# Will this change to a Trainium2 kernel pass its check?

The kernel runs 3 model parts in a row (stable3, qwenmoe, mobilellm) on the 8 cores of one Trainium2 chip. It is written with Tile and Bass and kept as a source tree under src/, which a build step joins into one file. The check builds it, runs it in the instruction-level simulator with the race detector on, and compares the outputs with a reference. The source before the change passes.

## The change

~~~diff
--- a/src/qwenmoe/config.py
+++ b/src/qwenmoe/config.py
@@ -2,7 +2,8 @@
 J = D // 128
 ROUTED, F = 3, 704 // 2
 EXPERTS = ROUTED + 1
-ROWS = [128, 128, 96]
+ROWS = [112, 112, 128]
+STARTS = [0, 112, 224]
 NEXT_T, NEXT = 48, 1152
 A = NEXT // 128
 B = J - A
--- a/src/qwenmoe/gateup.py
+++ b/src/qwenmoe/gateup.py
@@ -1,6 +1,6 @@
 from src.common import glu
 from src.common.matmul import accumulate
-from src.qwenmoe.config import J, ROUTED, ROWS
+from src.qwenmoe.config import J, ROUTED, ROWS, STARTS
 from src.qwenmoe.plan import HALF
 def start(cx):
     cx.q_hid, cx.q_turn, cx.q_gu = cx.arena.sb("q.hid"), 0, {}
@@ -10,13 +10,13 @@
     for j in range(J):
         w = cx.stream[f"q.{name}{e}{j // HALF}"]
         accumulate(cx, [
-            (bank[:rows, c], w[:, j % HALF, 128 * c : 128 * c + rows], cx.q_xg[:, j], j == 0 and c == 0, j == J - 1)
+            (bank[:rows, c], w[:, j % HALF, STARTS[c] : STARTS[c] + rows], cx.q_xg[:, j], j == 0 and c == 0, j == J - 1)
             for c, rows in enumerate(ROWS)
         ])
     cx.stream.retire(f"q.{name}{e}0", f"q.{name}{e}1")
 def unit(cx, e):
     tmp = cx.arena.sb(f"q.tmp{e % 2}")
-    spans = ((slice(0, 2), 128), (slice(2, 3), 96))
+    spans = ((slice(0, 2), ROWS[0]), (slice(2, 3), ROWS[2]))
     for span, rows in spans:
         glu.gate(cx, tmp[:rows, span], cx.q_gu["gate"][:rows, span], cx.q_r[:rows, ROUTED])
     for span, rows in spans:
--- a/src/qwenmoe/plan.py
+++ b/src/qwenmoe/plan.py
@@ -1,7 +1,7 @@
 from src.common.base import BF, CORES, F32, Bank, Buf
 from src.common.exchange import Route
 from src.common.stream import Load, pieces
-from src.qwenmoe.config import A, D, EXPERTS, F, J, ROUTED, ROWS, T
+from src.qwenmoe.config import A, D, EXPERTS, F, J, ROUTED, ROWS, STARTS, T
 BUFFERS = [
     Buf("q.gates", (ROUTED,), BF, "setup", "prepare", T),
     Buf("q.g", (J,), BF, "setup", "q.norm"),
@@ -40,12 +40,12 @@
                 def source(ins, name=name, e=e, half=half):
                     w = ins[f"qwenmoe_w_{name}"][e] if e < ROUTED else ins[f"qwenmoe_w_s{name[0]}"][:, :]
                     return w.rearrange("(p j) f -> p j f", j=J)[:, HALF * half : HALF * (half + 1)]
-                yield Load(f"q.{name}{e}{half}", (HALF, F), pieces(128, HALF, 4, source))
+                yield Load(f"q.{name}{e}{half}", (HALF, F), pieces(128, HALF, HALF if e > 1 else HALF // 2, source))
 def down_loads():
     for e in range(EXPERTS):
         for c, rows in enumerate(ROWS):
             def source(ins, e=e, c=c, rows=rows):
                 w = ins["qwenmoe_w_down"][e] if e < ROUTED else ins["qwenmoe_w_sd"][:, :]
-                return w[128 * c : 128 * c + rows, :]
+                return w[STARTS[c] : STARTS[c] + rows, :]
             yield Load(f"q.down{e}{c}", (D,), pieces(rows, D, D, source))
 
--- a/src/schedule.py
+++ b/src/schedule.py
@@ -35,7 +35,7 @@
     yield from m_plan.value_loads()
     yield from m_plan.out_loads()
     yield from m_plan.mlp_loads()
-HOLDS = {"q.gate10": "x1.slots", "q.up10": "x1"}
+HOLDS = {}
 def start_stream(cx):
     every = list(loads())
     for load in every:
--- a/src/stable3/output.py
+++ b/src/stable3/output.py
@@ -21,11 +21,12 @@
 def rows(cx):
     nc = cx.nc
     cx.y0 = cx.arena.sb("s.y")
-    for q in range(4):
-        bank = cx.arena.ps(f"s.rows{4 + q % 2}")
+    for half in range(2):
+        bank, p = cx.arena.ps(f"s.rows{4 + half}"), slice(64 * half, 64 * half + 64)
         for j in range(A):
-            nc.tensor.matmul(bank[:, j::A], cx.x1[:, j], cx.eye[:, 32 * q : 32 * (q + 1)], start=True, stop=True)
-        (nc.scalar.copy if q % 2 else nc.vector.tensor_copy)(cx.y0[:, 512 * q : 512 * (q + 1)], bank[:])
+            nc.tensor.transpose(bank[:, j], cx.x1[p, j], cx.eye[p, p])
+        out = cx.y0[:, 1024 * half : 1024 * (half + 1)].rearrange("t (p j) -> t p j", j=A)
+        (nc.scalar.copy if half else nc.vector.tensor_copy)(out, bank[:].rearrange("t j p -> t p j"))
 def rest_rows(cx):
     bank = cx.arena.ps("s.rest")
     for j in range(B):
--- a/src/stable3/plan.py
+++ b/src/stable3/plan.py
@@ -38,8 +38,8 @@
     Bank("s.yb", 0, (4, T)),
     Bank("x1.sum", 3, (192,)),
     Bank("x1b.sum", 3, (48,)),
-    Bank("s.rows4", 4, (512,), F32, T),
-    Bank("s.rows5", 5, (512,), F32, T),
+    Bank("s.rows4", 4, (A, 64), BF, T),
+    Bank("s.rows5", 5, (A, 64), BF, T),
     Bank("s.rest", 7, (B, 128), BF, T),
 ]
 def gate_up_loads():
@@ -47,7 +47,7 @@
         for name in ("gate", "up"):
             def source(ins, name=name, k=k):
                 return ins[f"stable3_w_{name}"][:, :].rearrange("(p k) f -> p k f", k=K)[:, k : k + STEP]
-            yield Load(f"s.{name}{k}", (STEP, F), pieces(128, STEP, 2, source))
+            yield Load(f"s.{name}{k}", (STEP, F), pieces(128, STEP, STEP, source))
 def down_loads():
     for c in range(CHUNKS):
         rows = 128 if c < FULL else REST
~~~

## Review

The change drops both HOLDS entries, repartitions the qwenmoe rows, widens DMA pieces and rewrites the stable3 output rows as transposes. How does src/schedule.py use HOLDS, and in what order do loads and phases run?

~~~text
$ cat -n src/schedule.py | sed -n '1,80p'
1	from contextlib import ExitStack
2	from functools import partial
3	from src.common import consts, tables
4	from src.common.arena import Arena
5	from src.common.exchange import Exchange
6	from src.common.stream import Stream
7	from src.common.warm import warm
8	from src.mobilellm import attend as m_attend
9	from src.mobilellm import mlp as m_mlp
10	from src.mobilellm import oproj as m_oproj
11	from src.mobilellm import output as m_output
12	from src.mobilellm import plan as m_plan
13	from src.mobilellm import prepare as m_prepare
14	from src.mobilellm import qkv as m_qkv
15	from src.qwenmoe import down as q_down
16	from src.qwenmoe import gateup as q_gateup
17	from src.qwenmoe import norm as q_norm
18	from src.qwenmoe import output as q_output
19	from src.qwenmoe import plan as q_plan
20	from src.stable3 import down as s_down
21	from src.stable3 import gateup as s_gateup
22	from src.stable3 import norm as s_norm
23	from src.stable3 import output as s_output
24	from src.stable3 import plan as s_plan
25	class Context:
26	    def __init__(self, tc, ins, outs):
27	        self.tc, self.nc, self.ins, self.outs = tc, tc.nc, ins, outs
28	def loads():
29	    yield from s_plan.gate_up_loads()
30	    yield from s_plan.down_loads()
31	    yield from q_plan.gate_up_loads()
32	    yield from q_plan.down_loads()
33	    yield from m_plan.key_loads()
34	    yield from m_plan.qkv_loads()
35	    yield from m_plan.value_loads()
36	    yield from m_plan.out_loads()
37	    yield from m_plan.mlp_loads()
38	HOLDS = {"q.gate10": "x1.slots", "q.up10": "x1"}
39	def start_stream(cx):
40	    every = list(loads())
41	    for load in every:
42	        load.hold = HOLDS.get(load.name)
43	    cx.stream = Stream(cx, every)
44	def open_exchange(cx):
45	    cx.exchange = Exchange(cx, cx.stack, ROUTES)
46	ROUTES = [*s_plan.ROUTES, *q_plan.ROUTES, *m_plan.ROUTES]
47	BUFFERS = [*consts.BUFFERS, *s_plan.BUFFERS, *q_plan.BUFFERS, *m_plan.BUFFERS, *(r.buffer() for r in ROUTES)]
48	BANKS = [*consts.BANKS, *s_plan.BANKS, *q_plan.BANKS, *m_plan.BANKS]
49	SCHEDULE = (
50	    ("setup", tables.log_exp, open_exchange, s_norm.load, q_norm.load, consts.setup, start_stream, partial(warm, count=80)),
51	    ("s.norm", s_norm.norm, tables.silu, m_prepare.load, consts.identify),
52	    ("s.gateup", s_gateup.gateup),
53	    ("prepare", s_norm.residual, q_norm.prepare, m_prepare.gains, m_prepare.rope_matrix, m_prepare.picks, tables.log_exp),
54	    ("s.down", s_down.down),
55	    ("x1", s_output.share),
56	    ("q.norm", q_norm.norm, q_gateup.start, partial(q_gateup.matmuls, name="gate", e=0)),
57	    ("q.factors", q_norm.factors, tables.silu),
58	    ("q.gateup0", partial(q_gateup.matmuls, name="up", e=0), partial(q_gateup.unit, e=0)),
59	    ("x1b", s_output.share_rest),
60	    ("q.gateup1", partial(q_gateup.expert, e=1)),
61	    ("q.gateup2", partial(q_gateup.expert, e=2)),
62	    ("s.out", s_output.rows),
63	    ("q.gateup3", partial(q_gateup.expert, e=3), tables.log_exp),
64	    ("q.down", q_down.down),
65	    ("x2", q_output.share),
66	    ("q.keep", q_down.keep, q_output.send_rest),
67	    ("m.keys", m_prepare.keys),
68	    ("x2.take", q_output.take),
69	    ("m.qkv", m_qkv.tokens, m_qkv.project),
70	    ("m.rotate", m_qkv.rotate),
71	    ("m.scores", m_attend.scores),
72	    ("m.newvals", m_qkv.new_values),
73	    ("m.softmax", m_attend.softmax_rows),
74	    ("m.weights", m_attend.weights),
75	    ("m.values", m_attend.values),
76	    ("m.oproj", m_oproj.oproj),
77	    ("x3", m_oproj.share),
78	    ("y1.sum", q_output.sum_rest),
79	    ("x3.take", m_oproj.take),
80	    ("m.mlp", m_mlp.norm, tables.silu, m_output.own, m_mlp.gateup, m_mlp.down),
~~~

src/schedule.py line 6 imports Stream from src/common/stream.py. How does it place loads, split pieces and wait before overwriting memory, and what does a hold do there?

~~~text
$ cat -n src/common/stream.py | sed -n '1,54p'
1	from src.common.arena import RING
2	from src.common.base import BF
3	from src.common.order import after
4	IN_FLIGHT = 5
5	class Load:
6	    def __init__(self, name, shape, pieces):
7	        self.name, self.shape, self.pieces, self.hold = name, tuple(shape), list(pieces), None
8	    @property
9	    def bytes(self):
10	        n = 2
11	        for d in self.shape:
12	            n *= d
13	        return -(-n // 32) * 32
14	def pieces(rows, total, step, source):
15	    for i in range(0, total, step):
16	        cut = slice(i, min(i + step, total))
17	        yield 0, rows, lambda t, cut=cut: t[:, cut], lambda ins, cut=cut: source(ins)[:, cut]
18	class Stream:
19	    def __init__(self, cx, loads):
20	        self.cx, self.loads, self.tiles = cx, loads, {}
21	        self.sems = [cx.tc.alloc_semaphore(f"stream{i}") for i in range(IN_FLIGHT)]
22	        self.next, self.live, self.head = 0, [], 0
23	        self.advance()
24	    def fits(self, start, size):
25	        return all(start + size <= a or b <= start for a, b, _ in self.live)
26	    def advance(self):
27	        while self.next < len(self.loads):
28	            load = self.loads[self.next]
29	            if load.hold and load.hold not in self.cx.exchange.arrivals:
30	                return
31	            start = self.head if self.head + load.bytes <= RING else 0
32	            if not self.fits(start, load.bytes):
33	                return
34	            self.live.append((start, start + load.bytes, load.name))
35	            self.head = start + load.bytes
36	            self.tiles[load.name] = self.issue(load, start)
37	            self.next += 1
38	    def issue(self, load, start):
39	        cx, sem = self.cx, self.sems[self.next % IN_FLIGHT]
40	        tile = cx.arena.ring(load.name, load.shape, BF, start)
41	        with cx.tc.tile_critical(done={(sem, 16 * len(load.pieces)): [tile]}, name=f"load {load.name}") as section:
42	            for lo, hi, view, source in load.pieces:
43	                cx.nc.sync.dma_start(out=view(tile[lo:hi]), in_=source(cx.ins)).then_inc(sem, 16)
44	        if load.hold:
45	            after(cx, section, cx.exchange.arrivals[load.hold], "the exchange has the DMA engines to itself")
46	        return tile
47	    def __getitem__(self, name):
48	        assert name in self.tiles, f"{name} is not loaded yet; live: {[n for _, _, n in self.live]}"
49	        return self.tiles[name]
50	    def retire(self, *names):
51	        for name in names:
52	            del self.tiles[name]
53	        self.live = [x for x in self.live if x[2] not in names]
54	        self.advance()
~~~

src/schedule.py line 42 feeds HOLDS into each load, and lines 49 to 80 give the phase order as far as m.mlp. What does the stable3 output produce in cx.y0 before it is rewritten?

~~~text
$ cat -n src/stable3/output.py | sed -n '1,34p'
1	from concourse import bass
2	from src.common.exchange import fold
3	from src.stable3.config import A, B, NEXT, T
4	def share(cx):
5	    nc, a = cx.nc, cx.arena
6	    slots = cx.exchange.send("x1.slots", cx.s_part[:].rearrange("p (R j) t -> p R (j t)", R=8))
7	    bank, mine = a.ps("x1.sum"), a.sb("x1.mine")
8	    fold(cx, bank[:], slots)
9	    nc.vector.tensor_add(mine[:], bank[:], cx.s_ownT[:].rearrange("p j t -> p (j t)"))
10	    cx.x1 = cx.exchange.send("x1", mine[:])[:].rearrange("p R (j t) -> p (R j) t", t=T)
11	    partb = a.sb("s.partb")
12	    nc.scalar.copy(partb[:], cx.s_rest[:])
13	    cx.x1b_slots = cx.exchange.send("x1b.slots", partb[:].rearrange("p j (h t) -> p (j h) t", h=2))
14	def share_rest(cx):
15	    nc, a = cx.nc, cx.arena
16	    bank, mine = a.ps("x1b.sum"), a.sb("x1b.mine")
17	    fold(cx, bank[:], cx.x1b_slots)
18	    own = cx.s_restT[:, bass.ds(cx.dve_id, 1)].rearrange("p c t -> p (c t)")
19	    nc.vector.tensor_add(mine[:], bank[:], own)
20	    cx.x1b = cx.exchange.send("x1b", mine[:])[:].rearrange("p (j h) t -> p j (h t)", h=2)
21	def rows(cx):
22	    nc = cx.nc
23	    cx.y0 = cx.arena.sb("s.y")
24	    for q in range(4):
25	        bank = cx.arena.ps(f"s.rows{4 + q % 2}")
26	        for j in range(A):
27	            nc.tensor.matmul(bank[:, j::A], cx.x1[:, j], cx.eye[:, 32 * q : 32 * (q + 1)], start=True, stop=True)
28	        (nc.scalar.copy if q % 2 else nc.vector.tensor_copy)(cx.y0[:, 512 * q : 512 * (q + 1)], bank[:])
29	def rest_rows(cx):
30	    bank = cx.arena.ps("s.rest")
31	    for j in range(B):
32	        cx.nc.tensor.transpose(bank[:, j], cx.x1b[:, j], cx.eye[:])
33	    cx.nc.vector.tensor_copy(cx.y0[:, NEXT:].rearrange("t (j p) -> t j p", p=128), bank[:])
34	    cx.nc.sync.dma_start(out=cx.outs[0][:, :], in_=cx.y0[:])
~~~

What banks, types and loads does the stable3 plan declare around the changed lines?

~~~text
$ cat -n src/stable3/plan.py | sed -n '1,56p'
1	from src.common.base import BF, F32, Bank, Buf
2	from src.common.exchange import Route
3	from src.common.stream import Load, pieces
4	from src.stable3.config import A, B, CHUNKS, D, F, FULL, K, REST, STEP, T
5	BUFFERS = [
6	    Buf("s.x", (D,), BF, "setup", "prepare", T),
7	    Buf("s.xn", (D,), BF, "s.norm", "s.norm", T),
8	    Buf("s.stats", (5, 6), F32, "s.norm", "s.norm", T),
9	    Buf("s.moments", (4,), F32, "s.norm", "s.norm", T),
10	    Buf("s.gb", (2, K), BF, "setup", "s.norm"),
11	    Buf("s.gbf", (2, K), F32, "s.norm", "s.norm"),
12	    Buf("s.own", (2, 128), BF, "prepare", "prepare", T),
13	    Buf("s.ownT", (2, T), BF, "prepare", "x1"),
14	    Buf("s.restT", (2 * B, T // 2), BF, "prepare", "x1b"),
15	    Buf("s.hT", (K, T), BF, "s.norm", "s.gateup"),
16	    Buf("s.tmp", (CHUNKS, T), F32, "s.gateup", "s.gateup"),
17	    Buf("s.hid", (CHUNKS, T), BF, "s.gateup", "s.down"),
18	    Buf("s.part", (A, T), BF, "s.down", "x1"),
19	    Buf("x1.mine", (192,), BF, "x1", "x1"),
20	    Buf("s.partb", (B, T), BF, "x1", "q.gateup0"),
21	    Buf("x1b.mine", (48,), BF, "x1b", "s.out"),
22	    Buf("s.y", (D,), BF, "s.out", "y1.rows", T),
23	]
24	ROUTES = [Route("x1.slots", "scatter", 192), Route("x1", "gather", 192), Route("x1b.slots", "scatter", 48), Route("x1b", "gather", 48)]
25	BANKS = [
26	    Bank("s.tr6", 6, (10, T), BF),
27	    Bank("s.tr7", 7, (10, T), BF),
28	    Bank("s.ownT", 4, (2, T), BF),
29	    Bank("s.restT", 5, (B, T), BF),
30	    Bank("s.gate0", 0, (4, T)),
31	    Bank("s.gate1", 1, (3, T)),
32	    Bank("s.up0", 2, (4, T)),
33	    Bank("s.up1", 3, (3, T)),
34	    Bank("s.y0", 4, (4, T)),
35	    Bank("s.y1", 5, (4, T)),
36	    Bank("s.y2", 6, (4, T)),
37	    Bank("s.y3", 7, (4, T)),
38	    Bank("s.yb", 0, (4, T)),
39	    Bank("x1.sum", 3, (192,)),
40	    Bank("x1b.sum", 3, (48,)),
41	    Bank("s.rows4", 4, (512,), F32, T),
42	    Bank("s.rows5", 5, (512,), F32, T),
43	    Bank("s.rest", 7, (B, 128), BF, T),
44	]
45	def gate_up_loads():
46	    for k in range(0, K, STEP):
47	        for name in ("gate", "up"):
48	            def source(ins, name=name, k=k):
49	                return ins[f"stable3_w_{name}"][:, :].rearrange("(p k) f -> p k f", k=K)[:, k : k + STEP]
50	            yield Load(f"s.{name}{k}", (STEP, F), pieces(128, STEP, 2, source))
51	def down_loads():
52	    for c in range(CHUNKS):
53	        rows = 128 if c < FULL else REST
54	        def source(ins, c=c, rows=rows):
55	            return ins["stable3_w_down"][128 * c : 128 * c + rows, :]
56	        yield Load(f"s.down{c}", (D,), pieces(rows, D, D, source))
~~~

src/stable3/plan.py lines 45 to 56 use K, STEP, CHUNKS, FULL and REST without values. What does src/stable3/config.py set for them and for A, B and NEXT?

~~~text
$ grep -rnE . src/stable3/config.py
1:T, D, EPS = 96, 2560, 1e-06
2:K = D // 128
3:F = 6912 // 8
4:FULL, REST = divmod(F, 128)
5:CHUNKS = FULL + 1
6:ROWS = [128] * FULL + [REST]
7:NEXT = 2048
8:A, B = NEXT // 128, (D - NEXT) // 128
9:STEP = 4
10:ALL = ("core_a", "core_b", "hbm")
11:SPEC = {
12:    "stable3_w_gate": (None, ALL),
13:    "stable3_w_up": (None, ALL),
14:    "stable3_w_down": (ALL, None),
15:}
~~~

src/qwenmoe/gateup.py is changed in its weight slice and spans. How do its unit and expert functions read banks and write q.hid, and when does each load retire?

~~~text
$ cat -n src/qwenmoe/gateup.py | sed -n '1,27p'
1	from src.common import glu
2	from src.common.matmul import accumulate
3	from src.qwenmoe.config import J, ROUTED, ROWS
4	from src.qwenmoe.plan import HALF
5	def start(cx):
6	    cx.q_hid, cx.q_turn, cx.q_gu = cx.arena.sb("q.hid"), 0, {}
7	def matmuls(cx, name, e):
8	    bank = cx.q_gu[name] = cx.arena.ps(f"q.gu{cx.q_turn % 3}")
9	    cx.q_turn += 1
10	    for j in range(J):
11	        w = cx.stream[f"q.{name}{e}{j // HALF}"]
12	        accumulate(cx, [
13	            (bank[:rows, c], w[:, j % HALF, 128 * c : 128 * c + rows], cx.q_xg[:, j], j == 0 and c == 0, j == J - 1)
14	            for c, rows in enumerate(ROWS)
15	        ])
16	    cx.stream.retire(f"q.{name}{e}0", f"q.{name}{e}1")
17	def unit(cx, e):
18	    tmp = cx.arena.sb(f"q.tmp{e % 2}")
19	    spans = ((slice(0, 2), 128), (slice(2, 3), 96))
20	    for span, rows in spans:
21	        glu.gate(cx, tmp[:rows, span], cx.q_gu["gate"][:rows, span], cx.q_r[:rows, ROUTED])
22	    for span, rows in spans:
23	        glu.up(cx, cx.q_hid[:rows, e, span], tmp[:rows, span], cx.q_gu["up"][:rows, span], cx.q_r[:rows, e])
24	def expert(cx, e):
25	    matmuls(cx, "gate", e)
26	    matmuls(cx, "up", e)
27	    unit(cx, e)
~~~

src/qwenmoe/gateup.py line 13 sets the start flag for j 0 and c 0 alone, whose output now spans 112 partitions while c 2 spans 128. What do the docs say of start and PSUM flags?

~~~text
$ grep -rnE 'start=True|start=False|start flag|has_written|pending.?zero|accumulat(e|ion) (flag|group)' docs
(library or docs, not printed)
~~~

The docs search pointed to 02-psum.md 124 to 173 for the zero region. 02-psum.md says that start clears a bank's written bits, not its data, over each 32-partition quadrant written. How does the flag treat 112 started rows before 128?

~~~text
$ cat -n docs/trainium-docs/memories/02-psum.md | sed -n '124,174p'
(library or docs, not printed)
~~~

02-psum.md lines 127 and 166 count whole quadrants, so 112 started rows clear the bank's bits on all 128 partitions. Does src/stable3/gateup.py retire a load before its last read, now that loads may follow at once?

~~~text
$ cat -n src/stable3/gateup.py | sed -n '1,22p'
1	from src.common import glu
2	from src.common.matmul import accumulate
3	from src.stable3.config import K, ROWS, STEP
4	def gateup(cx):
5	    a, hT = cx.arena, cx.s_hT
6	    banks = {name: (a.ps(f"s.{name}0"), a.ps(f"s.{name}1")) for name in ("gate", "up")}
7	    for k0 in range(0, K, STEP):
8	        for name in ("gate", "up"):
9	            w = cx.stream[f"s.{name}{k0}"]
10	            for k in range(k0, k0 + STEP):
11	                accumulate(cx, [
12	                    (banks[name][c // 4][:rows, c % 4], w[:, k - k0, 128 * c : 128 * c + rows], hT[:, k], k == 0 and c % 4 == 0, k == K - 1)
13	                    for c, rows in enumerate(ROWS)
14	                ])
15	            cx.stream.retire(f"s.{name}{k0}")
16	    tmp, hid = a.sb("s.tmp"), a.sb("s.hid")
17	    for b, span in ((0, slice(0, 4)), (1, slice(4, 6)), (1, slice(6, 7))):
18	        rows = 96 if span.start == 6 else 128
19	        part = slice(span.start - 4 * b, span.stop - 4 * b)
20	        glu.gate(cx, tmp[:rows, span], banks["gate"][b][:rows, part])
21	        glu.up(cx, hid[:rows, span], tmp[:rows, span], banks["up"][b][:rows, part])
22	    cx.s_hid = hid
~~~

In the down projection, does src/stable3/down.py retire each s.down load after its last read?

~~~text
$ cat -n src/stable3/down.py | sed -n '1,22p'
1	from src.common.evac import spread
2	from src.common.matmul import accumulate
3	from src.stable3.config import A, B, CHUNKS, NEXT, ROWS
4	def _columns(w, j):
5	    return w[:, j:NEXT:A] if j < A else w[:, NEXT + 128 * (j - A) : NEXT + 128 * (j - A + 1)]
6	def _jobs(cx, c, banks, blocks):
7	    rows = ROWS[c]
8	    w = cx.stream[f"s.down{c}"][:rows]
9	    return [
10	        (banks[i // 4][:, i % 4], _columns(w, j), cx.s_hid[:rows, c], c == 0 and i % 4 == 0, c == CHUNKS - 1)
11	        for i, j in enumerate(blocks)
12	    ]
13	def down(cx):
14	    a = cx.arena
15	    banks, rest = [a.ps(f"s.y{i}") for i in range(4)], [a.ps("s.yb")]
16	    for c in range(CHUNKS):
17	        accumulate(cx, _jobs(cx, c, banks, range(A)))
18	        accumulate(cx, _jobs(cx, c, rest, range(A, A + B)))
19	        cx.stream.retire(f"s.down{c}")
20	    cx.s_part = a.sb("s.part")
21	    spread(cx, [(cx.s_part[:, 4 * i : 4 * i + 4], bank[:]) for i, bank in enumerate(banks)])
22	    cx.s_rest = rest[0]
~~~

Both stable3 stages retire after their matmuls. The new rows function takes 64-partition inputs and the eye block at partition 64. Which lines of the tensor engine page decide a 64-row transpose at partition 64?

~~~text
$ grep -rnE '[Rr]ow tile|tile_position|partition 64|transpose.*(identity|dtype|partition)|K ?(=|≤|<=) ?64' docs/trainium-docs/engines/01-tensor-engine.md
(library or docs, not printed)
~~~

The page search pointed to 01-tensor-engine.md lines 385 to 455: is a 64-row tile at partition 64 legal?

~~~text
$ cat -n docs/trainium-docs/engines/01-tensor-engine.md | sed -n '385,446p'
(library or docs, not printed)
~~~

01-tensor-engine.md line 431 derives the row tile from start partitions 0, 32, 64 or 96, and line 433 asks for one bank per row tile; stable3/plan.py gives banks 4 and 5. Does the changed kernel pass the check?

## Verdict

1. HOLDS is emptied. Ring placement in stream.py lines 31 to 36 follows the load order and unchanged tile sizes. stable3 gateup.py line 15 and down.py line 19 retire after the matmuls, so a load issued sooner onto the bytes of a retired stable3 load is still traced after the reads of that load. Closed.
2. The removed order made each of two loads wait for an arrival; a deadlock through the SP queue looks unlikely, but the scheduler's final order was not seen.
3. The rows 112 + 112 + 128 = 352 equal F, and STARTS matches. The greatest risk is the start flag of c 0, now on 112 rows, before c 2 on 128. By 02-psum.md lines 127 and 166, start clears the bits of whole quadrants: 112 rows reach four, thus all 128 partitions, and c 2 has its own columns. gate and up read the rows written. Closed.
4. rows(): 16 * 64 * 2 = 2048 bytes fill one bank; 64-element runs are even and aligned; both layouts put x1[p, j] at column 16p + j. Row tiles 0 and 64 use banks 4 and 5. Bass's own checks on a 64-row transpose were not read and stay open, likely harmless.

Forecast: passes.

## The check

~~~text
tile_stack_stable3_qwenmoe_mobilellm.py: 37 modules, 1106 lines
Relative error of output 0 in the simulator: 3.004e-03
Relative error of output 1 in the simulator: 4.558e-03
Relative error of output 2 in the simulator: 5.935e-03
1 passed
~~~

## What the pass rests on

The check passed, and the quadrant rule for the 112 started rows decided the closest hazard. Which Bank declarations in src/ name banks 0, 1 and 2, whose stale bits the qwenmoe gate and up tiles inherit?

~~~text
$ grep -rnE 'Bank\("' src
src/qwenmoe/plan.py:23:    Bank("q.gatesB", 6, (ROUTED, T)),
src/qwenmoe/plan.py:24:    Bank("q.stats", 3, (T,)),
src/qwenmoe/plan.py:26:    Bank("q.y0", 4, (5, T)),
src/qwenmoe/plan.py:27:    Bank("q.y1", 5, (4, T)),
src/qwenmoe/plan.py:28:    Bank("q.y2", 6, (4, T)),
src/qwenmoe/plan.py:29:    Bank("q.y3", 7, (3, T)),
src/qwenmoe/plan.py:30:    Bank("x2.sum", 0, (A, 12)),
src/qwenmoe/plan.py:31:    Bank("y1.sum", 6, (192,)),
src/qwenmoe/plan.py:32:    Bank("q.out6", 6, (8, 128), BF, T),
src/qwenmoe/plan.py:33:    Bank("q.out7", 7, (8, 128), BF, T),
src/stable3/plan.py:26:    Bank("s.tr6", 6, (10, T), BF),
src/stable3/plan.py:27:    Bank("s.tr7", 7, (10, T), BF),
src/stable3/plan.py:28:    Bank("s.ownT", 4, (2, T), BF),
src/stable3/plan.py:29:    Bank("s.restT", 5, (B, T), BF),
src/stable3/plan.py:30:    Bank("s.gate0", 0, (4, T)),
src/stable3/plan.py:31:    Bank("s.gate1", 1, (3, T)),
src/stable3/plan.py:32:    Bank("s.up0", 2, (4, T)),
src/stable3/plan.py:33:    Bank("s.up1", 3, (3, T)),
src/stable3/plan.py:34:    Bank("s.y0", 4, (4, T)),
src/stable3/plan.py:35:    Bank("s.y1", 5, (4, T)),
src/stable3/plan.py:36:    Bank("s.y2", 6, (4, T)),
src/stable3/plan.py:37:    Bank("s.y3", 7, (4, T)),
src/stable3/plan.py:38:    Bank("s.yb", 0, (4, T)),
src/stable3/plan.py:39:    Bank("x1.sum", 3, (192,)),
src/stable3/plan.py:40:    Bank("x1b.sum", 3, (48,)),
src/stable3/plan.py:41:    Bank("s.rows4", 4, (A, 64), BF, T),
src/stable3/plan.py:42:    Bank("s.rows5", 5, (A, 64), BF, T),
src/stable3/plan.py:43:    Bank("s.rest", 7, (B, 128), BF, T),
src/mobilellm/plan.py:45:    Bank("m.kT1", 1, (SLOTS, 128), BF),
src/mobilellm/plan.py:46:    Bank("m.kT2", 2, (SLOTS, 128), BF),
src/mobilellm/plan.py:47:    Bank("m.stats", 3, (12,)),
src/mobilellm/plan.py:48:    Bank("m.gT", 6, (2 * J,), BF),
src/mobilellm/plan.py:49:    Bank("m.qkv", 2, (9, 12)),
src/mobilellm/plan.py:50:    Bank("m.v", 5, (KV * E,), BF, 12),
src/mobilellm/plan.py:51:    Bank("m.newk", 1, (36,)),
src/mobilellm/plan.py:52:    Bank("m.rope", 3, (ROWS,)),
src/mobilellm/plan.py:53:    Bank("m.vrows", 5, (E,), F32, ROWS),
src/mobilellm/plan.py:54:    Bank("m.scores", 4, (S + 2,), F32, ROWS),
src/mobilellm/plan.py:55:    Bank("m.pT3", 3, (SLOTS // 2, ROWS), BF),
src/mobilellm/plan.py:56:    Bank("m.pT1", 1, (SLOTS // 2, ROWS), BF),
(50 lines in all)
~~~

The start flag stands in src/qwenmoe/gateup.py, now in its changed form. What are the exact lines of the matmul job and the spans there?

~~~text
$ cat -n src/qwenmoe/gateup.py | sed -n '1,27p'
1	from src.common import glu
2	from src.common.matmul import accumulate
3	from src.qwenmoe.config import J, ROUTED, ROWS, STARTS
4	from src.qwenmoe.plan import HALF
5	def start(cx):
6	    cx.q_hid, cx.q_turn, cx.q_gu = cx.arena.sb("q.hid"), 0, {}
7	def matmuls(cx, name, e):
8	    bank = cx.q_gu[name] = cx.arena.ps(f"q.gu{cx.q_turn % 3}")
9	    cx.q_turn += 1
10	    for j in range(J):
11	        w = cx.stream[f"q.{name}{e}{j // HALF}"]
12	        accumulate(cx, [
13	            (bank[:rows, c], w[:, j % HALF, STARTS[c] : STARTS[c] + rows], cx.q_xg[:, j], j == 0 and c == 0, j == J - 1)
14	            for c, rows in enumerate(ROWS)
15	        ])
16	    cx.stream.retire(f"q.{name}{e}0", f"q.{name}{e}1")
17	def unit(cx, e):
18	    tmp = cx.arena.sb(f"q.tmp{e % 2}")
19	    spans = ((slice(0, 2), ROWS[0]), (slice(2, 3), ROWS[2]))
20	    for span, rows in spans:
21	        glu.gate(cx, tmp[:rows, span], cx.q_gu["gate"][:rows, span], cx.q_r[:rows, ROUTED])
22	    for span, rows in spans:
23	        glu.up(cx, cx.q_hid[:rows, e, span], tmp[:rows, span], cx.q_gu["up"][:rows, span], cx.q_r[:rows, e])
24	def expert(cx, e):
25	    matmuls(cx, "gate", e)
26	    matmuls(cx, "up", e)
27	    unit(cx, e)
~~~

The warm function of src/common/warm.py writes a bank named warm with start=True, which would clear bits. Where in src/ is warm called, before or between the qwenmoe gate and up phases?

~~~text
$ grep -rnE 'warm|^ROWS|^STARTS' src
src/qwenmoe/config.py:5:ROWS = [112, 112, 128]
src/qwenmoe/config.py:6:STARTS = [0, 112, 224]
src/stable3/config.py:6:ROWS = [128] * FULL + [REST]
src/mobilellm/config.py:4:ROWS = B * KV * G
src/schedule.py:7:from src.common.warm import warm
src/schedule.py:50:    ("setup", tables.log_exp, open_exchange, s_norm.load, q_norm.load, consts.setup, start_stream, partial(warm, count=80)),
src/common/warm.py:1:def warm(cx, count, columns=128):
src/common/warm.py:2:    bank = cx.arena.ps("warm")
src/common/consts.py:12:BANKS = [Bank("warm", 1, (512,))]
~~~

The lines show bank 0 in s.gate0, s.yb and x2.sum, and warm on bank 1, called in setup alone; they do not list the q.gu banks, and q.gu0 is likely on bank 0 too. Does a start flag that reaches three quadrants, with rows cut 96, 128 and 128, still clear what c 1 and c 2 need?

In gateup.py line 13 one start flag, for j 0 and c 0, clears the bank for all three column blocks. With 112 rows it covers four quadrants of 32. With 96 rows it covers three, so partitions 96 to 127 keep the bits that the s.yb matmuls set in bank 0. The first c 1 matmul, with start off and 128 rows, would add onto bytes that s.yb wrote. The row cuts stay consistent: 96 + 128 + 128 = 352, and the spans follow, so the lost clearing is the one fault.

~~~diff
--- a/src/qwenmoe/config.py
+++ b/src/qwenmoe/config.py
@@ -2,8 +2,8 @@
 J = D // 128
 ROUTED, F = 3, 704 // 2
 EXPERTS = ROUTED + 1
-ROWS = [112, 112, 128]
-STARTS = [0, 112, 224]
+ROWS = [96, 128, 128]
+STARTS = [0, 96, 224]
 NEXT_T, NEXT = 48, 1152
 A = NEXT // 128
 B = J - A
--- a/src/qwenmoe/gateup.py
+++ b/src/qwenmoe/gateup.py
@@ -16,7 +16,7 @@
     cx.stream.retire(f"q.{name}{e}0", f"q.{name}{e}1")
 def unit(cx, e):
     tmp = cx.arena.sb(f"q.tmp{e % 2}")
-    spans = ((slice(0, 2), ROWS[0]), (slice(2, 3), ROWS[2]))
+    spans = ((slice(0, 1), ROWS[0]), (slice(1, 3), ROWS[2]))
     for span, rows in spans:
         glu.gate(cx, tmp[:rows, span], cx.q_gu["gate"][:rows, span], cx.q_r[:rows, ROUTED])
     for span, rows in spans:
~~~

A bad read: the simulator likely raises "potentially conflicting with" at the first c 1 matmul into q.gu0, naming the s.yb tile on bank 0, with no race report and no deadlock.

~~~text
tile_stack_stable3_qwenmoe_mobilellm.py: 37 modules, 1106 lines
E   concourse.bass_interp.WorkerFailure: Worker process crashed during simulation: 1 (exit code 1), 2 (exit code 1), 3 (exit code 1), 4 (exit code 1), 5 (exit code 1), 6 (exit code 1), 8 (exit code 1)
E   Worker 1 raised RuntimeError: Attempt to read data for psum tensor q_gu0_108_1040 (id: 18) accessed memory that's potentially conflicting with
E     - s_yb_92_827 (debug: Some(OpDebugInfo(OpDebugInfoData { op_name: None, tensorizer_id: None, filename: Some("tile_stack_stable3_qwenmoe_mobilellm.py"), lineno: Some(108), bass_funcname: Some("common_arena__Arena.ps"), kernel_name: Some("test_tile_stack_stable3_qwenmoe_mobilellm:timed_kernel"), 
E    [len(self.mem_ids) = 61]
E   caused by RuntimeError: in instruction I-1042: OpDebugInfo(OpDebugInfoData { op_name: None, tensorizer_id: None, filename: Some("tile_stack_stable3_qwenmoe_mobilellm.py"), lineno: Some(624), bass_funcname: Some("common_matmul__accumulate"), kernel_name: Some("test_tile_stack_stable3_qwenmoe_mobilellm:timed_kernel"), 
E   (The other workers' errors are in this exception's `raised`, and on stderr.)
1 failed
~~~

## Why

In src/qwenmoe/gateup.py, each q.gu tile gets start at j 0 and c 0 alone. By docs/trainium-docs/memories/02-psum.md, the simulator's start=True clears the written bits of the whole 2 KiB bank on every 32-partition quadrant its output touches; group check aside, a start=False matmul overwrites where the bit is clear, and raises if, on a set bit, it would accumulate onto data another tensor wrote last. The 112 rows touch all four quadrants, so c 2 begins on clear bits in all 128 rows. With rows cut 96, 128 and 128, the run failed in accumulate: q.gu0 met bytes of s.yb. The pass does not isolate the emptied HOLDS, larger pieces or transposes. In these runs, q.gu tiles held where the first block touched every quadrant later blocks wrote; q.gu0 failed where it touched three of four.

Read before the verdict: src/schedule.py:1-80, src/common/stream.py:1-54, src/stable3/output.py:1-34, src/stable3/plan.py:1-56, src/qwenmoe/gateup.py:1-27, docs/trainium-docs/memories/02-psum.md:124-174, src/stable3/gateup.py:1-22, src/stable3/down.py:1-22, docs/trainium-docs/engines/01-tensor-engine.md:385-446.
